# Will this change to a Trainium2 kernel pass its check?

The kernel runs 3 model parts in a row (switch, bloom560, glmedge) on the 8 cores of one Trainium2 chip. It is written with Tile and Bass and kept as a source tree under src/, which a build step joins into one file. The check builds it, runs it in the instruction-level simulator with the race detector on, and compares the outputs with a reference. The source before the change passes.

## The change

~~~diff
--- a/src/bloom560/attention.py
+++ b/src/bloom560/attention.py
@@ -1,16 +1,22 @@
+from src.bloom560.qkv import K, Q, TURNED, V, Projection
 from src.common.arena import BF
 from src.common.kernel import ACTF, ALU
 PHASES = ((0, 0), (1, 0), (0, 1), (1, 1))
 SLOTS = 4
-V = (slice(0, 128), slice(2, 130))
+ALL = (slice(0, 128), slice(2, 130))
 OWN = (slice(0, 64), slice(63, 127))
 SUM = (64, 127)
 class Phase:
-    def __init__(self, k, x, t):
-        self.k, self.x, self.t = k, x, t
+    def __init__(self, k, x, t, projections):
+        self.k, self.x, self.t, self.projections = k, x, t, projections
         self.h, self.c = PHASES[x]
         self.q, self.key = (k.a.qb2, k.a.kb2) if self.h else (k.a.qa2, k.a.ka2)
         self.tiles, self.keys = range(4 * self.c, 4 * self.c + 4), range(4 * self.c + 4)
+    def wait_for(self, *what):
+        for projection in self.projections[: self.c + 1]:
+            for m in what:
+                for counter, tick in projection.ticks[m]:
+                    counter.wait(self.k.nc.tensor, tick)
     def slot(self):
         s = self.t["s1"]
         self.t["s1"] += 1
@@ -20,6 +26,8 @@
         return s, self.k.a.bank(2 * (s % 2), 2)
     def score(self, i):
         k, a, nc = self.k, self.k.a, self.k.nc
+        if i == self.tiles[0]:
+            self.wait_for(Q, K)
         n, (s, out) = 128 * i + 128, self.slot()
         for x in range(0, n, 512):
             last = nc.tensor.matmul(out[:, x : min(n, x + 512)], self.q[:, 128 * i : 128 * i + 128], self.key[:, x : min(n, x + 512)], start=True, stop=True)
@@ -53,6 +61,7 @@
         lo = max(128 * j, 512 * c)
         n = 512 * c + 512 - lo
         if j == 0:
+            self.wait_for(TURNED)
             k.act.wait(nc.tensor, t["rows", self.x])
         if s >= 2:
             k.act.wait(nc.tensor, t["exp", s - 2])
@@ -74,7 +83,7 @@
         for i in range(first, 4 * c + 4):
             out = a.bank(6 + self.x % 2)[:, 128 * (i - 4 * c) : 128 * (i - 4 * c) + 128]
             p = a.pt2[:, s % SLOTS, 128 * (i - first) : 128 * (i - first) + 128]
-            last = nc.tensor.matmul(out, p, a.v2[:, j, V[self.h]], start=j == 0 and i == first, stop=i == j, skip_group_check=True)
+            last = nc.tensor.matmul(out, p, a.v2[:, j, ALL[self.h]], start=j == 0 and i == first, stop=i == j, skip_group_check=True)
         t["mix", s] = t["mixed", self.x] = k.pe(last)
     def finish(self):
         k, a, nc, v, dve, bank = self.k, self.k.a, self.k.nc, self.k.nc.vector, self.k.dve, 6 + self.x % 2
@@ -88,7 +97,7 @@
         k.pe.wait(nc.scalar, k.pe(last))
         mix = a.mix2[64 * self.h : 64 * self.h + 64, :, 64 * self.c : 64 * self.c + 64].rearrange("p s (b j) -> p b s j", b=2)
         self.t["sent", self.x] = k.act(nc.scalar.copy(mix, turned.rearrange("p (b s j) -> p b s j", b=2, s=8)))
-def beside(one, two):
+def beside(one, two, steps={}, tail=()):
     todo = [] if two is None else list(two.keys)
     behind = None
     for i in range(4):
@@ -100,26 +109,35 @@
             if behind is not None:
                 two.mix(behind)
             behind = j
+        if i in steps:
+            steps[i]()
     if one is not None:
         one.terms()
+    if tail:
+        tail[0]()
     if two is not None:
         two.mix(behind)
     if one is not None:
         one.rows()
+    if tail:
+        tail[1]()
     if two is not None:
         two.finish()
-def attention(k, project):
-    nc, t = k.nc, {"s1": 0, "s2": 0}
-    phases = [Phase(k, x, t) for x in range(4)]
-    def wait(ticks):
-        for counter, tick in ticks.values():
-            counter.wait(nc.tensor, tick)
-    wait(project(0))
-    beside(phases[0], None)
-    beside(phases[1], phases[0])
-    phases[1].slot(), phases[1].slot()
-    wait(project(1))
-    beside(phases[2], phases[1])
+def attention(k, loads):
+    t = {"s1": 0, "s2": 0}
+    one, two = Projection(k, 0, (0, 1, 3, 5)), Projection(k, 1, (3, 1, 6, 6))
+    phases = [Phase(k, x, t, (one, two)) for x in range(4)]
+    one.project(K)
+    one.project(Q)
+    one.project(V)
+    beside(phases[0], None, steps={3: one.turn})
+    def keys():
+        two.project(K, one.ticks[K])
+        k.pe.wait(k.nc.sync, k.pe.n)
+        loads()
+    beside(phases[1], phases[0], tail=(keys, lambda: two.project(Q, one.ticks[V])))
+    free = lambda: [(k.act, t["sent", 0])]
+    beside(phases[2], phases[1], steps={1: lambda: two.project(V, free()), 2: two.turn})
     beside(phases[3], phases[2])
     beside(None, phases[3])
 
--- a/src/bloom560/qkv.py
+++ b/src/bloom560/qkv.py
@@ -1,29 +1,32 @@
 from src.bloom560.config import KIN
 from src.common.arena import BF
 from src.common.kernel import ACTF, ALU, chain
-def project(k, c):
-    nc, a, pe, v, s = k.nc, k.a, k.pe, k.nc.vector, k.nc.scalar
-    z = (a.zall2_1 if c else a.zall2_0)[:].rearrange("p r k (b j) -> p k b r j", b=2)
-    cols, t = slice(512 * c, 512 * c + 512), {}
-    ticks = {}
-    for m in (1, 0, 2):
-        bank = a.bank(m)
-        ticks[m] = pe(chain(nc, bank.rearrange("p (b r j) -> p b r j", b=2, r=8), ((a.wqkv2[:, i, m, :], z[:, i, :, :, :]) for i in range(KIN))))
-        rows_a, rows_b = slice(0, 64), slice(64, 128)
-        pe.wait(s, ticks[m])
-        if m == 2:
-            vt_tick = k.act(s.activation(a.vt2[:, cols], bank, ACTF.Identity, bias=a.bias2[:, 2:3]))
-            continue
-        pe.wait(v, ticks[m])
-        tile_a, tile_b, bias, scale = (a.ka2, a.kb2, a.bias2[:, 1:2], 1.0) if m else (a.qa2, a.qb2, a.bias2[:, 0:1], 0.125)
-        first = a.bias2[rows_a, 1:2] if m else a.bias2[rows_a, 3:4]
-        t["kq"[m == 0] + "a"] = k.act, k.act(s.activation(tile_a[rows_a, cols], bank[rows_a, :], ACTF.Identity, bias=first, scale=scale))
-        t["kq"[m == 0] + "b"] = k.dve, k.dve(v.tensor_scalar(tile_b[rows_b, cols], bank[rows_b, :], bias[rows_b, :], scale, op0=ALU.add, op1=ALU.mult))
-    k.act.wait(nc.tensor, vt_tick)
-    vt = a.bank(3, dtype=BF)[:, 0:512]
-    for i in range(4):
-        last = nc.tensor.transpose(vt[:, 128 * i : 128 * i + 128], a.vt2[:, 512 * c + 128 * i : 512 * c + 128 * i + 128], a.ident[:])
-    pe.wait(s, pe(last))
-    t["v"] = k.act, k.act(s.copy(a.v2[:, 4 * c : 4 * c + 4, :].rearrange("p i (h e) -> p i h e", h=2)[:, :, :, 0:64], vt.rearrange("p (i h e) -> p i h e", i=4, h=2)))
-    return t
+Q, K, V, TURNED = range(4)
+class Projection:
+    def __init__(self, k, c, banks):
+        self.k, self.c, self.banks, self.ticks = k, c, banks, {}
+    def project(self, m, free=()):
+        k, a, c, nc, v, s = self.k, self.k.a, self.c, self.k.nc, self.k.nc.vector, self.k.nc.scalar
+        z = (a.zall2_1 if c else a.zall2_0)[:].rearrange("p r k (b j) -> p k b r j", b=2)
+        for counter, tick in free:
+            counter.wait(nc.tensor, tick)
+        cols, bank, head_a, head_b = slice(512 * c, 512 * c + 512), a.bank(self.banks[m]), slice(0, 64), slice(64, 128)
+        k.pe.wait(s, k.pe(chain(nc, bank.rearrange("p (b r j) -> p b r j", b=2, r=8), ((a.wqkv2[:, i, m, :], z[:, i, :, :, :]) for i in range(KIN)))))
+        if m == V:
+            self.ticks[V] = [(k.act, k.act(s.activation(a.vt2[:, cols], bank, ACTF.Identity, bias=a.bias2[:, 2:3])))]
+            return
+        k.pe.wait(v, k.pe.n)
+        tile_a, tile_b, scale, bias_a = (a.ka2, a.kb2, 1.0, a.bias2[:, 1:2]) if m == K else (a.qa2, a.qb2, 0.125, a.bias2[:, 3:4])
+        one = k.act(s.activation(tile_a[head_a, cols], bank[head_a, :], ACTF.Identity, bias=bias_a[head_a, :], scale=scale))
+        two = k.dve(v.tensor_scalar(tile_b[head_b, cols], bank[head_b, :], a.bias2[head_b, m : m + 1], scale, op0=ALU.add, op1=ALU.mult))
+        self.ticks[m] = [(k.act, one), (k.dve, two)]
+    def turn(self):
+        k, a, c, nc = self.k, self.k.a, self.c, self.k.nc
+        k.act.wait(nc.tensor, self.ticks[V][0][1])
+        vt = a.bank(self.banks[TURNED], dtype=BF)[:, 0:512]
+        for i in range(4):
+            last = nc.tensor.transpose(vt[:, 128 * i : 128 * i + 128], a.vt2[:, 512 * c + 128 * i : 512 * c + 128 * i + 128], a.ident[:])
+        k.pe.wait(nc.scalar, k.pe(last))
+        out = a.v2[:, 4 * c : 4 * c + 4, :].rearrange("p i (h e) -> p i h e", h=2)[:, :, :, 0:64]
+        self.ticks[TURNED] = [(k.act, k.act(nc.scalar.copy(out, vt.rearrange("p (i h e) -> p i h e", i=4, h=2))))]
 
--- a/src/bloom560/sections.py
+++ b/src/bloom560/sections.py
@@ -1,4 +1,4 @@
-from src.bloom560 import attention, front, load, mlp, outproj, prepare, qkv
+from src.bloom560 import attention, front, load, mlp, outproj, prepare
 from src.common.norm import LN_EXP
 from src.common.order import finished, section
 from src.common.warm import warm
@@ -19,7 +19,6 @@
         finished(k, k.dve, "z2t")
         prepare.pad(k)
 def attend(k):
-    nc = k.nc
     with section(
         k, "bloom_attention",
         pe="ps ident wqkv2 zall2_0 zall2_1 vt2 qa2 qb2 ka2 kb2 cc2 future pt2 v2 nat2 zeros",
@@ -28,25 +27,21 @@
         pool="strip3 odd3",
     ):
         glm_front.constants(k)
-        def project(c):
-            ticks = qkv.project(k, c)
-            if c:
-                k.pe.wait(nc.sync, k.pe.n)
-                load.load_up(k, (2, 7))
-                load.load_row_biases(k)
-                load.load_down(k, range(2, 5))
-            return ticks
-        warm(k, 3, 20)
-        attention.attention(k, project)
+        def loads():
+            load.load_up(k, (2, 7))
+            load.load_row_biases(k)
+            load.load_down(k, range(2, 6))
+        warm(k, 3, 16)
+        attention.attention(k, loads)
 def feed(k):
     nc = k.nc
     with section(
         k, "bloom_mlp",
         pe="ps zeros ones brow2 ident y0b got2 wo2 z3 h3t hid2 y1b odd3h " + " ".join(f"wu2_{i} wd2_{i}" for i in range(8)),
         act="ps mv2 shift2 z3 h3t gm2f bm2f hid2 cols y1b r3",
-        dve="ps st2 mv2 shift2 z3 h3t gm2f bm2f y1b junk3 r3 odd3 odd3r odd3h x4own strip3 own3 g3 g3f w3g w3u",
+        dve="ps st2 mv2 shift2 z3 h3t gm2f bm2f y1b junk3 r3 odd3 odd3r odd3h strip3 own3 g3 g3f w3g w3u",
     ):
-        late = load.load_down(k, (5, 6, 7))
+        late = load.load_down(k, (6, 7))
         gain = glm_load.load_gain(k)
         warm(k, 2, 12)
         ticks = outproj.project(k)
@@ -58,7 +53,10 @@
         k.pe.wait(nc.sync, k.pe.n)
         glm_load.load_down(k)
         nc.scalar.preload_act_table_set(LN_EXP)
-        glm_mlp.fold(k, loaded)
+        glm_mlp.fold(k, loaded, "gate", range(8))
+        glm_mlp.fold(k, loaded, "up", range(4))
         done = mlp.down(k, gelu, late)
         glm_front.turn(k, *glm_front.round_rows(k, done))
+        finished(k, k.dve, "x4own")
+        glm_mlp.fold(k, loaded, "up", range(4, 8))
 
--- a/src/common/exchange.py
+++ b/src/common/exchange.py
@@ -8,10 +8,14 @@
             inc = cc.remote_dma_broadcast_einops(out, in_, remote_sem=sem, local_sem=cc.sems[-1], **pattern)
             cc.wait_inc(sem, inc, acquire=[out])
             cc.wait_inc(cc.sems[-1], k.nc.gpsimd.remote_dma_broadcast_local_sem_inc, acquire_for_writing=[in_], block_collective=True)
-def to_rank0(k, tile, every, place, store):
+def on_rank0(k, work):
+    for arm in k.tc.SwitchCoreId([mybir.EngineType.SP], n=128):
+        if arm.logical % 8 == 0:
+            work()
+def to_rank0(k, tile, every, place):
     tc = k.tc
     with tc.collective(replica_groups=CORES, shared_outs=[every], sems=1, stream="outputs") as cc:
-        for arm in tc.SwitchCoreId([mybir.EngineType.Pool, mybir.EngineType.SP], n=128):
+        for arm in tc.SwitchCoreId([mybir.EngineType.Pool], n=128):
             rank = arm.logical % 8
             if rank:
                 peer = get_cc_xor_peer_info(arm.logical, rank, node_id_4=arm.node_id_4)
@@ -21,23 +25,23 @@
             cc.wait_entry_barrier(synchronizes=[])
             masks = [get_cc_xor_peer_info(arm.logical ^ r, r, node_id_4=arm.node_id_4).peer_dma_mask for r in range(1, 8)]
             cc.wait_inc(cc.sems[0], sum(mask.bit_count() for mask in masks), acquire=[every])
-            store()
 def rows_to_rank0(k, tile, every, out):
     sync, n = k.nc.sync, tile.shape[1]
     through_hbm = every is None
-    every = every if every is not None else k.nc.dram_tensor(f"{tile.display_name}_all", [8, 128, n], BF)
+    every = k.nc.dram_tensor(f"{tile.display_name}_all", [8, 128, n], BF) if through_hbm else every
     rows = out[:, :].rearrange("(b r j) f -> b j r f", b=4, r=8)
+    sync.dma_start(out=rows[:, :, 0, :], in_=tile[:])
     def store():
         for b in range(4):
-            sync.dma_start(out=rows[b, :, 0, :], in_=tile[32 * b : 32 * b + 32, :])
             part = every[1:, 32 * b : 32 * b + 32, :].rearrange("r j f -> j r f") if through_hbm else every[32 * b : 32 * b + 32, 1:, :]
             sync.dma_start(out=rows[b, :, 1:, :], in_=part)
-    place = (lambda rank: every[rank, :, :]) if through_hbm else (lambda rank: every[:, rank, :])
-    to_rank0(k, tile, every[:, :, :], place, store)
+    to_rank0(k, tile, every[:, :, :], (lambda rank: every[rank, :, :]) if through_hbm else (lambda rank: every[:, rank, :]))
+    return store
 def columns_to_rank0(k, tile, every, out):
     n = tile.shape[1]
     def store():
         k.nc.sync.dma_start(out=out[:, 0:n], in_=tile[:])
         k.nc.sync.dma_start(out=out[:, n:], in_=every[:, 1:, :].rearrange("p r f -> p (r f)"))
-    to_rank0(k, tile, every[:], lambda rank: every[:, rank, :], store)
+    to_rank0(k, tile, every[:], lambda rank: every[:, rank, :])
+    on_rank0(k, store)
 
--- a/src/glmedge/mlp.py
+++ b/src/glmedge/mlp.py
@@ -1,20 +1,21 @@
 from src.common.kernel import ACTF, ALU
 from src.glmedge.config import FT, KT
 BANKS = (0, 1, 2, 7)
-def fold(k, loaded):
+def fold(k, loaded, name, tiles):
     a, v, dve = k.a, k.nc.vector, k.dve
-    for ticket in loaded["g"]:
+    if "g" in loaded:
+        for ticket in loaded.pop("g"):
+            v.wait_ge(*ticket)
+        dve.wait(v, dve(v.tensor_copy(a.g3f[:], a.g3[:])))
+    for ticket in loaded.pop(name, ()):
         v.wait_ge(*ticket)
-    dve.wait(v, dve(v.tensor_copy(a.g3f[:], a.g3[:])))
-    for w, name in ((a.w3g, "gate"), (a.w3u, "up")):
-        for ticket in loaded[name]:
-            v.wait_ge(*ticket)
-        for t in range(KT):
-            last = v.tensor_scalar_mul(w[:, 0, t, :], w[:, 0, t, :], a.g3f[:, 0, t : t + 1])
-        dve.wait(v, dve(last))
-        for t in range(KT):
-            last = v.scalar_tensor_tensor(w[:, 0, t, :], w[:, 1, t, :], a.g3f[:, 1, t : t + 1], w[:, 0, t, :], op0=ALU.mult, op1=ALU.add)
-        dve(last)
+    w = a.w3g if name == "gate" else a.w3u
+    for t in tiles:
+        last = v.tensor_scalar_mul(w[:, 0, t, :], w[:, 0, t, :], a.g3f[:, 0, t : t + 1])
+    dve.wait(v, dve(last))
+    for t in tiles:
+        last = v.scalar_tensor_tensor(w[:, 0, t, :], w[:, 1, t, :], a.g3f[:, 1, t : t + 1], w[:, 0, t, :], op0=ALU.mult, op1=ALU.add)
+    dve(last)
 def gate_up(k):
     nc, a, pe, v, s, dve, act = k.nc, k.a, k.pe, k.nc.vector, k.nc.scalar, k.dve, k.act
     hid = a.hid3[:].rearrange("p m t -> p (m t)")
--- a/src/schedule.py
+++ b/src/schedule.py
@@ -1,5 +1,5 @@
 from src.bloom560 import sections as bloom
-from src.common.exchange import columns_to_rank0, exchange, rows_to_rank0
+from src.common.exchange import columns_to_rank0, exchange, on_rank0, rows_to_rank0
 from src.glmedge import sections as glm
 from src.switch import sections as switch
 HEADS, ROWS = "R p S t -> S p R t", "R (S j) a f -> S (R j) a f"
@@ -16,10 +16,11 @@
         exchange(k, [(out[:], a.z2t[:, c, :, :]) for c, out in enumerate((a.zall2_0, a.zall2_1))], repeat="R p k t -> S p R k t")
         bloom.attend(k)
         exchange(k, [(a.got2[:], a.mix2[:])], rearrange=HEADS)
-        rows_to_rank0(k, a.y0b, None, k.outs[0])
+        store_y0 = rows_to_rank0(k, a.y0b, None, k.outs[0])
         bloom.feed(k)
         exchange(k, [(a.x4[:], a.x4own[:])], repeat="R p k m -> S p R k m")
-        rows_to_rank0(k, a.y1b, a.y1all, k.outs[1])
+        store_y1 = rows_to_rank0(k, a.y1b, a.y1all, k.outs[1])
+        on_rank0(k, lambda: (store_y0(), store_y1()))
         glm.feed(k)
         exchange(k, [(a.parts3[:], a.part3[:])], rearrange="R p S f -> S p R f")
         glm.finish(k)
~~~

## Review

The diff reorders the projections inside the attention phases and hands PSUM banks (0, 1, 3, 5) and (3, 1, 6, 6) to them. This look reads lines 1 to 80 of the old attention.py: which banks do score, the second pass, mix and finish use, and which waits guard each bank?

~~~text
$ cat -n src/bloom560/attention.py | sed -n '1,80p'
1	from src.common.arena import BF
2	from src.common.kernel import ACTF, ALU
3	PHASES = ((0, 0), (1, 0), (0, 1), (1, 1))
4	SLOTS = 4
5	V = (slice(0, 128), slice(2, 130))
6	OWN = (slice(0, 64), slice(63, 127))
7	SUM = (64, 127)
8	class Phase:
9	    def __init__(self, k, x, t):
10	        self.k, self.x, self.t = k, x, t
11	        self.h, self.c = PHASES[x]
12	        self.q, self.key = (k.a.qb2, k.a.kb2) if self.h else (k.a.qa2, k.a.ka2)
13	        self.tiles, self.keys = range(4 * self.c, 4 * self.c + 4), range(4 * self.c + 4)
14	    def slot(self):
15	        s = self.t["s1"]
16	        self.t["s1"] += 1
17	        if ("read", s - 2) in self.t:
18	            counter, tick = self.t["read", s - 2]
19	            counter.wait(self.k.nc.tensor, tick)
20	        return s, self.k.a.bank(2 * (s % 2), 2)
21	    def score(self, i):
22	        k, a, nc = self.k, self.k.a, self.k.nc
23	        n, (s, out) = 128 * i + 128, self.slot()
24	        for x in range(0, n, 512):
25	            last = nc.tensor.matmul(out[:, x : min(n, x + 512)], self.q[:, 128 * i : 128 * i + 128], self.key[:, x : min(n, x + 512)], start=True, stop=True)
26	        k.pe.wait(nc.vector, k.pe(last))
27	        self.t["read", s] = k.dve, k.dve(nc.vector.tensor_tensor_reduce(
28	            out=out[:, 0:n], in0=out[:, 0:n], in1=a.alibi2[:, self.h, 1024 - n : 1024], scale=-1.0, scalar=3.0e38,
29	            op0=ALU.add, op1=ALU.min, accum_out=a.negm2[:, self.h, i : i + 1],
30	        ))
31	    def terms(self):
32	        a, v, h, dve = self.k.a, self.k.nc.vector, self.h, self.k.dve
33	        own = slice(self.tiles[0], self.tiles[-1] + 1)
34	        dve.wait(v, dve.n)
35	        dve.wait(v, dve(v.tensor_tensor(a.negm2[:, h, own], a.negm2[:, h, own], a.slr2[:, h, own], op=ALU.subtract)))
36	        dve.wait(v, dve(v.tensor_copy(a.cc2[:, h, own, 0], a.negm2[:, h, own])))
37	        self.t["terms", self.x] = dve(v.tensor_tensor(a.cc2[:, h, own, 1], a.negm2[:, h, own], a.cc2[:, h, own, 0], op=ALU.subtract))
38	    def rows(self):
39	        k, a, nc = self.k, self.k.a, self.k.nc
40	        k.dve.wait(nc.tensor, self.t["terms", self.x])
41	        s, out = self.slot()
42	        for i in self.tiles:
43	            last = nc.tensor.matmul(out[0:2, 128 * (i % 4) : 128 * (i % 4) + 128], a.cc2[:, self.h, i, :], a.ident[:], start=True, stop=True)
44	        k.pe.wait(nc.scalar, k.pe(last))
45	        at = 0 if self.h else 64
46	        tick = k.act(nc.scalar.copy(self.q[at : at + 2, 512 * self.c : 512 * self.c + 512], out[0:2, 0:512]))
47	        self.t["read", s] = k.act, tick
48	        self.t["rows", self.x] = tick
49	    def weigh(self, j):
50	        k, a, nc, t, c = self.k, self.k.a, self.k.nc, self.t, self.c
51	        s = t["s2"]
52	        t["s2"] += 1
53	        lo = max(128 * j, 512 * c)
54	        n = 512 * c + 512 - lo
55	        if j == 0:
56	            k.act.wait(nc.tensor, t["rows", self.x])
57	        if s >= 2:
58	            k.act.wait(nc.tensor, t["exp", s - 2])
59	        out, diagonal = a.bank(4 + s % 2)[:, 0:n], 128 * j >= 512 * c
60	        last = nc.tensor.matmul(out, self.key[:, 128 * j : 128 * j + 128], self.q[:, lo : lo + n], start=True, stop=not diagonal)
61	        if diagonal:
62	            last = nc.tensor.matmul(out[:, 0:128], a.ident[:], a.future[:], start=False, stop=True)
63	        k.pe.wait(nc.scalar, k.pe(last))
64	        if s >= SLOTS:
65	            k.pe.wait(nc.scalar, t["mix", s - SLOTS])
66	        t["exp", s] = k.act(nc.scalar.activation(a.pt2[:, s % SLOTS, 0:n], out, ACTF.Exp, bias=a.slr2[:, self.h, j : j + 1]))
67	        self.t[self.x, j] = s
68	    def mix(self, j):
69	        k, a, nc, t, c = self.k, self.k.a, self.k.nc, self.t, self.c
70	        s, first = t[self.x, j], max(j, 4 * c)
71	        if j == 0 and self.x >= 2:
72	            k.act.wait(nc.tensor, t["sent", self.x - 2])
73	        k.act.wait(nc.tensor, t["exp", s])
74	        for i in range(first, 4 * c + 4):
75	            out = a.bank(6 + self.x % 2)[:, 128 * (i - 4 * c) : 128 * (i - 4 * c) + 128]
76	            p = a.pt2[:, s % SLOTS, 128 * (i - first) : 128 * (i - first) + 128]
77	            last = nc.tensor.matmul(out, p, a.v2[:, j, V[self.h]], start=j == 0 and i == first, stop=i == j, skip_group_check=True)
78	        t["mix", s] = t["mixed", self.x] = k.pe(last)
79	    def finish(self):
80	        k, a, nc, v, dve, bank = self.k, self.k.a, self.k.nc, self.k.nc.vector, self.k.dve, 6 + self.x % 2
~~~

Score slots use banks 0-1 and 2-3, and c=0 scores span at most 512 columns, so banks 1 and 3 stay free there; weigh uses 4-5, mix 6-7. Open hazards: bank reuse, weight loads issued after the K projection while wqkv2 and zall2_1 are still read, wd2_5 loaded earlier, the sync queue order, and the fold/x4own order. Where are wqkv2, zall2, wu2 and wd2 placed and used?

~~~text
$ grep -rnE 'wqkv2|zall2|wu2|wd2' src
src/bloom560/sections.py:25:        pe="ps ident wqkv2 zall2_0 zall2_1 vt2 qa2 qb2 ka2 kb2 cc2 future pt2 v2 nat2 zeros",
src/bloom560/sections.py:45:        pe="ps zeros ones brow2 ident y0b got2 wo2 z3 h3t hid2 y1b odd3h " + " ".join(f"wu2_{i} wd2_{i}" for i in range(8)),
src/bloom560/mlp.py:16:                w = getattr(a, f"wu2_{t}")
src/bloom560/mlp.py:32:            w = getattr(a, f"wd2_{m // 4}")
src/bloom560/plan.py:3:    **{f"wd2_{c}": (WD2 + 8192 * c, [4, 1024], BF) for c in range(8)},
src/bloom560/plan.py:4:    **{f"wu2_{c}": (WU2 + 8192 * c, [4096], BF) for c in range(8)},
src/bloom560/plan.py:6:    **stack(WQ2, ("wraw2", [3, 6, 128], BF), ("wqkv2", [6, 3, 128], BF), end=A0),
src/bloom560/plan.py:14:    **stack(A0 + 22_016, ("zall2_0", [8, 6, 64], BF), ("zall2_1", [8, 6, 64], BF), ("mix2", [8, 128], BF), ("got2", [8, 128], BF)),
src/bloom560/prepare.py:43:            out = a.wqkv2[0:43, t - 1, :, :]
src/bloom560/prepare.py:46:            scaled = act(s.activation(a.wqkv2[:, t, :, :], a.wraw2[:, :, t, :], ACTF.Copy, scale=a.ga2f[:, t : t + 1]))
src/bloom560/load.py:28:        tile = getattr(k.a, f"wu2_{c}")
src/bloom560/load.py:32:    tiles = {c: getattr(k.a, f"wd2_{c}") for c in chunks}
src/bloom560/qkv.py:6:    z = (a.zall2_1 if c else a.zall2_0)[:].rearrange("p r k (b j) -> p k b r j", b=2)
src/bloom560/qkv.py:11:        ticks[m] = pe(chain(nc, bank.rearrange("p (b r j) -> p b r j", b=2, r=8), ((a.wqkv2[:, i, m, :], z[:, i, :, :, :]) for i in range(KIN))))
src/switch/sections.py:87:        act="ps gm1f hc relu1 eo back wraw2 ga2f wqkv2",
src/switch/sections.py:88:        dve="ps gm1f hc relu1 hid1 eo back alibi2 slope2 slr2 counti ga2 gx2 gm2 bm2 ga2f gx2f gm2f bm2f wqkv2 wext2",
src/schedule.py:16:        exchange(k, [(out[:], a.z2t[:, c, :, :]) for c, out in enumerate((a.zall2_0, a.zall2_1))], repeat="R p k t -> S p R k t")
~~~

The grep places wqkv2 in the stack from WQ2 in src/bloom560/plan.py:6, zall2 in the stack at A0 + 22_016 on line 14, and wd2_c and wu2_c at 8192-byte steps from WD2 and WU2 on lines 3-4. This look reads the whole plan: do wu2_2, wu2_7 and wd2_2 to wd2_5 meet wqkv2, zall2_1 or another attention tile?

~~~text
$ cat -n src/bloom560/plan.py | sed -n '1,60p'
1	from src.common.arena import A0, BF, F32, W0, WD2, WO2, WQ2, WU2, stack
2	PLAN = {
3	    **{f"wd2_{c}": (WD2 + 8192 * c, [4, 1024], BF) for c in range(8)},
4	    **{f"wu2_{c}": (WU2 + 8192 * c, [4096], BF) for c in range(8)},
5	    **stack(WO2, ("wo2", [8, 1024], BF)),
6	    **stack(WQ2, ("wraw2", [3, 6, 128], BF), ("wqkv2", [6, 3, 128], BF), end=A0),
7	    **stack(WU2 + 16_384, ("wext2", [3, 6, 128], BF), end=WU2 + 21_504),
8	    **stack(W0 + 57_344, ("alibi2", [2, 1024], F32), end=WU2),
9	    **stack(
10	        A0,
11	        ("y0b", [768], BF), ("z2", [768], BF), ("z2t", [2, 6, 64], BF), ("qa2", [1024], BF), ("ka2", [1024], BF), ("qb2", [1024], BF), ("kb2", [1024], BF),
12	        ("vt2", [1024], BF), ("v2", [8, 130], BF), ("pt2", [4, 512], BF), ("nat2", [4, 64], BF), end=A0 + 22_016,
13	    ),
14	    **stack(A0 + 22_016, ("zall2_0", [8, 6, 64], BF), ("zall2_1", [8, 6, 64], BF), ("mix2", [8, 128], BF), ("got2", [8, 128], BF)),
15	    **stack(A0 + 22_016, ("hid2", [32, 128], BF), ("h3t", [8, 128], BF), ("z3", [1024], BF)),
16	    **stack(A0 + 38_944, ("y1b", [1024], BF), ("brow2", [2, 1024], BF), end=A0 + 45_088),
17	    **stack(
18	        A0 + 47_136,
19	        ("slope2", [2], BF), ("ga2", [6], BF), ("ba2", [6], BF), ("gx2", [6], BF), ("bx2", [6], BF), ("ga2f", [6], F32), ("gx2f", [6], F32),
20	        ("gm2", [8], BF), ("bm2", [8], BF), ("gm2f", [8], F32), ("bm2f", [8], F32), ("slr2", [2, 8], F32), ("negm2", [2, 8], F32),
21	        ("cc2", [2, 8, 2], BF), ("rec2", [8], F32), ("bias2", [4], F32), ("st2", [4, 6], F32), ("mv2", [2], F32), ("shift2", [1], F32), end=A0 + 48_160,
22	    ),
23	}
~~~

The plan's offsets are given in names such as WD2, WU2, WQ2 and A0, which the grep over src showed without their values. This look searches the tree for their definitions: what numbers stand behind the names?

~~~text
$ grep -rnE '\b(WD2|WU2|WQ2|A0)\b' src
src/bloom560/plan.py:1:from src.common.arena import A0, BF, F32, W0, WD2, WO2, WQ2, WU2, stack
src/bloom560/plan.py:3:    **{f"wd2_{c}": (WD2 + 8192 * c, [4, 1024], BF) for c in range(8)},
src/bloom560/plan.py:4:    **{f"wu2_{c}": (WU2 + 8192 * c, [4096], BF) for c in range(8)},
src/bloom560/plan.py:6:    **stack(WQ2, ("wraw2", [3, 6, 128], BF), ("wqkv2", [6, 3, 128], BF), end=A0),
src/bloom560/plan.py:7:    **stack(WU2 + 16_384, ("wext2", [3, 6, 128], BF), end=WU2 + 21_504),
src/bloom560/plan.py:8:    **stack(W0 + 57_344, ("alibi2", [2, 1024], F32), end=WU2),
src/bloom560/plan.py:10:        A0,
src/bloom560/plan.py:12:        ("vt2", [1024], BF), ("v2", [8, 130], BF), ("pt2", [4, 512], BF), ("nat2", [4, 64], BF), end=A0 + 22_016,
src/bloom560/plan.py:14:    **stack(A0 + 22_016, ("zall2_0", [8, 6, 64], BF), ("zall2_1", [8, 6, 64], BF), ("mix2", [8, 128], BF), ("got2", [8, 128], BF)),
src/bloom560/plan.py:15:    **stack(A0 + 22_016, ("hid2", [32, 128], BF), ("h3t", [8, 128], BF), ("z3", [1024], BF)),
src/bloom560/plan.py:16:    **stack(A0 + 38_944, ("y1b", [1024], BF), ("brow2", [2, 1024], BF), end=A0 + 45_088),
src/bloom560/plan.py:18:        A0 + 47_136,
src/bloom560/plan.py:21:        ("cc2", [2, 8, 2], BF), ("rec2", [8], F32), ("bias2", [4], F32), ("st2", [4, 6], F32), ("mv2", [2], F32), ("shift2", [1], F32), end=A0 + 48_160,
src/switch/plan.py:1:from src.common.arena import A0, BF, F32, I32, WD2, WU2, stack
src/switch/plan.py:3:E0 = WD2
src/switch/plan.py:4:N0 = WU2 + 37_376
src/switch/plan.py:6:    **stack(E0, ("w_e_gate", [6, 1536], BF), ("w_e_up", [6, 1536], BF), ("w_e_down", [12, 768], BF), end=WU2),
src/switch/plan.py:7:    **stack(N0, ("w_raw", [3, 6, 192], BF), ("w_qkv", [6, 3, 128], BF), ("wo1", [8, 768], BF), end=WU2 + 65_536),
src/switch/plan.py:8:    **stack(WU2 + 28_672, ("xo", [768], BF)),
src/switch/plan.py:9:    **stack(WU2 + 30_720, ("bias_a", [1920], BF), ("bias_b", [1408], BF), end=N0),
src/switch/plan.py:10:    **stack(A0, ("x1all", [8, 768], BF), ("h1t", [6, 1024], BF)),
src/switch/plan.py:11:    **stack(WU2 + 24_576, ("rb1", [1024], F32)),
src/switch/plan.py:12:    **stack(A0, ("s1", [2, 1024], F32), ("p1", [2, 1024], BF), ("pt1", [2, 1024], BF), ("nat1", [4, 64], BF)),
src/switch/plan.py:13:    **stack(A0 + 24_576, ("qa1", [1024], BF), ("k1", [1024], BF), ("v1", [8, 2, 65], BF), ("qb1", [512], BF), ("mix1", [8, 128], BF), ("got1", [8, 128], BF)),
src/switch/plan.py:15:        A0 + 35_872,
src/switch/plan.py:19:    **stack(WU2 + 21_504, ("junk_v", [768], BF), ("junk_s", [768], BF)),
src/switch/plan.py:21:        A0,
src/switch/plan.py:23:        ("back", [2, 768], BF), ("relu1", [2, SLOTS], F32), end=A0 + 22_016,
src/switch/plan.py:26:        A0 + 48_160,
src/switch/plan.py:27:        ("r1", [8], F32), ("r1h", [8], BF), ("r1l", [8], BF), ("negm1", [12], F32), ("rec1", [4], F32), ("rr", [8], F32), ("rhl", [2], BF), end=A0 + 48_640,
src/switch/plan.py:31:    WU2 + 61_184,
src/switch/plan.py:37:    ("rank", [8], F32), ("val", [2, 2], F32), ("nrow", [2], F32), ("nrowb", [2], BF), ("cnt", [64], F32), ("selg", [2, 128], BF), ("ncmax", [12], F32), ("flag", [2], I32), end=WU2 + 65_536,
src/common/arena.py:6:WD2, WU2, WO2, WQ2 = 0, 65_536, 131_072, 147_456
src/common/arena.py:7:A0 = 158_208
src/glmedge/plan.py:1:from src.common.arena import A0, BF, F32, WO2, WU2, stack
src/glmedge/plan.py:3:    **stack(WO2, ("w3g", [2, 8, 768], BF), ("w3u", [2, 8, 768], BF), end=A0 + 22_016),
src/glmedge/plan.py:4:    **stack(WU2, ("wd3", [6, 2048], BF)),
src/glmedge/plan.py:5:    **stack(A0 + 22_016, ("part3", [8, 256], BF), ("parts3", [8, 256], BF)),
src/glmedge/plan.py:6:    **stack(WU2 + 24_576, ("y2all", [8, 256], BF), ("y1all", [8, 1024], BF)),
src/glmedge/plan.py:7:    **stack(A0 + 30_208, ("hid3", [6, 128], BF), ("gate3", [768], F32), ("y2b", [256], BF), ("junk3", [512], BF), ("x4own", [8, 16], BF), end=A0 + 38_400),
(44 lines in all)
~~~

With WD2=0, WU2=65_536 and A0=158_208, wqkv2 begins at 152_064 and zall2_1 at 186_368, above the end of wu2_7 at 65_536+8*8192=131_072 and of wd2_5 at 49_152, so the early wu2 and wd2 loads miss both. This look reads src/common/arena.py, named in those results: what are W0 and bank()?

~~~text
$ cat -n src/common/arena.py | sed -n '1,70p'
1	from concourse import mybir
2	BF, F32, I32 = mybir.dt.bfloat16, mybir.dt.float32, mybir.dt.int32
3	SIZE = {BF: 2, F32: 4, I32: 4}
4	BYTES = 210_944
5	W0 = 0
6	WD2, WU2, WO2, WQ2 = 0, 65_536, 131_072, 147_456
7	A0 = 158_208
8	C0 = 206_848
9	def nbytes(free, dtype):
10	    n = SIZE[dtype]
11	    for x in free:
12	        n *= x
13	    return n
14	class Arena:
15	    def __init__(self, tc, *plans):
16	        nc = tc.nc
17	        nc.alloc_sbuf_tensor("arena", [128, BYTES], mybir.dt.uint8)
18	        base = nc.sbuf_base - BYTES
19	        self.plan = {}
20	        for plan in plans:
21	            for name, (offset, free, dtype) in plan.items():
22	                assert name not in self.plan and offset % 32 == 0 and offset + nbytes(free, dtype) <= BYTES, name
23	                self.plan[name] = (offset, free, dtype)
24	                setattr(self, name, nc.alloc_sbuf_tensor_at(name, [128, *free], dtype, offset=base + offset))
25	        self.ps = nc.alloc_psum_tensor("ps", [128, 4096], F32)
26	    def bank(self, b, n=1, dtype=F32):
27	        view = self.ps[:, 512 * b : 512 * (b + n)]
28	        return view if dtype == F32 else view.bitcast(dtype)
29	def stack(base, *items, end=BYTES):
30	    plan, at = {}, base
31	    for name, free, dtype in items:
32	        plan[name] = (at, free, dtype)
33	        at += -(-nbytes(free, dtype) // 32) * 32
34	    assert at <= end, (items[-1][0], at, end)
35	    return plan
~~~

The plan lists the tiles but not the order of the phases, and the first look ended at line 80 of attention.py. This look reads the rest: which bank takes the turned output of finish, in what order does beside issue score, weigh, mix, rows and finish, and what stood around the old projections?

~~~text
$ cat -n src/bloom560/attention.py | sed -n '79,130p'
79	    def finish(self):
80	        k, a, nc, v, dve, bank = self.k, self.k.a, self.k.nc, self.k.nc.vector, self.k.dve, 6 + self.x % 2
81	        out = a.bank(bank).rearrange("p (u e) -> p u e", u=4)
82	        k.pe.wait(v, self.t["mixed", self.x])
83	        dve.wait(v, dve(v.reciprocal(a.rec2[:, 0:4], out[:, :, SUM[self.h]])))
84	        dve.wait(nc.tensor, dve(v.tensor_tensor(a.nat2[:], out[:, :, OWN[self.h]], a.rec2[:, 0:4].unsqueeze(2).broadcast_to([128, 4, 64]), op=ALU.mult)))
85	        turned = a.bank(bank, dtype=BF)[0:64, 0:512]
86	        for u in range(4):
87	            last = nc.tensor.transpose(turned[:, 128 * u : 128 * u + 128], a.nat2[:, u, :], a.ident[:])
88	        k.pe.wait(nc.scalar, k.pe(last))
89	        mix = a.mix2[64 * self.h : 64 * self.h + 64, :, 64 * self.c : 64 * self.c + 64].rearrange("p s (b j) -> p b s j", b=2)
90	        self.t["sent", self.x] = k.act(nc.scalar.copy(mix, turned.rearrange("p (b s j) -> p b s j", b=2, s=8)))
91	def beside(one, two):
92	    todo = [] if two is None else list(two.keys)
93	    behind = None
94	    for i in range(4):
95	        if one is not None:
96	            one.score(one.tiles[i])
97	        for _ in range(-(-len(todo) // (4 - i))):
98	            j = todo.pop(0)
99	            two.weigh(j)
100	            if behind is not None:
101	                two.mix(behind)
102	            behind = j
103	    if one is not None:
104	        one.terms()
105	    if two is not None:
106	        two.mix(behind)
107	    if one is not None:
108	        one.rows()
109	    if two is not None:
110	        two.finish()
111	def attention(k, project):
112	    nc, t = k.nc, {"s1": 0, "s2": 0}
113	    phases = [Phase(k, x, t) for x in range(4)]
114	    def wait(ticks):
115	        for counter, tick in ticks.values():
116	            counter.wait(nc.tensor, tick)
117	    wait(project(0))
118	    beside(phases[0], None)
119	    beside(phases[1], phases[0])
120	    phases[1].slot(), phases[1].slot()
121	    wait(project(1))
122	    beside(phases[2], phases[1])
123	    beside(phases[3], phases[2])
124	    beside(None, phases[3])
~~~

Bank 6 belongs to phase 0 and is freed by tick sent 0, which the V projection waits on; phase 1 uses bank 7. No c=0 score reaches bank 1, and wait_for(Q, K) covers banks 1 and 3 before slots 10 and 11. The weight loads remain: which ticket and waits does src/bloom560/load.py give load_up, load_down and load_row_biases?

~~~text
$ cat -n src/bloom560/load.py | sed -n '1,60p'
1	from src.common import columns
2	from src.common.kernel import src
3	def load_qkv(k, zeros):
4	    st, a, ins = k.stream, k.a, k.ins
5	    k.pool.wait(k.nc.sync, zeros)
6	    for i, name in enumerate("qkv"):
7	        w = ins[f"bloom560_w_{name}"]
8	        st.load(a.wraw2, a.wraw2[:, i, :, :], w[0:768, :].rearrange("(p k) c -> p k c", p=128))
9	        st.load(a.wext2, a.wext2[0:42, i, :, :], w[768:1020, :].rearrange("(p k) c -> p k c", p=42))
10	        st.load(a.wext2, a.wext2[42:43, i, 0:4, :], w[1020:1024, :].rearrange("(p k) c -> p k c", p=1))
11	    for ext, name in ((a.gx2, "bloom560_g_a"), (a.bx2, "bloom560_b_a")):
12	        columns.direct(k, ext, name, 6, first=768, rows=42)
13	        st.load(ext, ext[42:43, 0:4], ins[name][1020:1024].rearrange("(p k) -> p k", p=1))
14	def load_vectors(k):
15	    st, a, ins = k.stream, k.a, k.ins
16	    for tile, name in ((a.ga2, "bloom560_g_a"), (a.ba2, "bloom560_b_a")):
17	        columns.direct(k, tile, name, 6)
18	    for tile, name in ((a.gm2, "bloom560_g_m"), (a.bm2, "bloom560_b_m")):
19	        columns.direct(k, tile, name, 8)
20	    st.load(a.slope2, a.slope2[:], src(ins["bloom560_slope"], 0, (0, 128), (1, 2)))
21	def load_out_projection(k):
22	    w = k.ins["bloom560_w_o"][:, :].rearrange("(k p) c -> p k c", p=128)
23	    for i in range(0, 8, 4):
24	        k.stream.load(k.a.wo2, k.a.wo2[:, i : i + 4, :], w[:, i : i + 4, :])
25	def load_up(k, chunks):
26	    w = k.ins["bloom560_w_up"][:, :].rearrange("(p k) f -> p k f", p=128)
27	    for c in chunks:
28	        tile = getattr(k.a, f"wu2_{c}")
29	        k.stream.load(tile, tile[:], w[:, c, :])
30	def load_down(k, chunks):
31	    w = k.ins["bloom560_w_down"][:, :].rearrange("(c k p) f -> c p k f", p=128, k=4)
32	    tiles = {c: getattr(k.a, f"wd2_{c}") for c in chunks}
33	    return {c: k.stream.load(tile, tile[:], w[c, :, :, :]) for c, tile in tiles.items()}
34	def load_row_biases(k):
35	    for i, name in enumerate(("b_o", "b_down")):
36	        k.stream.load(k.a.brow2, k.a.brow2[0:1, i, :], k.ins[f"bloom560_{name}"][:].unsqueeze(0))
~~~

Besides load.py, whose lines answer for the tickets, the diff turns on section and finished, which src/bloom560/sections.py imports from src/common/order.py. This look reads that file: what does entering or leaving a section wait on, and what does finished release?

~~~text
$ cat -n src/common/order.py | sed -n '1,70p'
1	from contextlib import contextmanager
2	class Counter:
3	    def __init__(self, tc, name, engine):
4	        self.sem, self.engine, self.n = tc.alloc_semaphore(name), engine, 0
5	        self.seen = {}
6	    def __call__(self, ins, by=1):
7	        ins.then_inc(self.sem, by)
8	        self.n += by
9	        return self.n
10	    def wait(self, engine, tick):
11	        if tick > self.seen.get(engine, 0):
12	            engine.wait_ge(self.sem, tick)
13	            self.seen[engine] = tick
14	    def reset(self):
15	        self.n, self.seen = 0, {}
16	def finished(k, counter, *names):
17	    k.early.setdefault((counter.sem, counter.n), []).extend(getattr(k.a, x)[:] for x in names)
18	@contextmanager
19	def section(k, name, **uses):
20	    counters = dict(pe=k.pe, act=k.act, dve=k.dve, pool=k.pool)
21	    for c in counters.values():
22	        c.reset()
23	    k.stream.reset()
24	    k.early, done = {}, {}
25	    with k.tc.tile_critical(name=name, done=done):
26	        yield
27	        for which, names in uses.items():
28	            c = counters[which]
29	            assert c.n, (name, which)
30	            done.setdefault((c.sem, c.n), []).extend(getattr(k.a, x)[:] for x in names.split())
31	        for key, tensors in (*k.early.items(), *k.stream.done.items()):
32	            done.setdefault(key, []).extend(tensors)
~~~

load.py passes loads through k.stream.load with tickets; order.py:25-32 hands each tile to its counter at section end, and finished adds an early key for x4own. In attend, load_up takes chunks 2 and 7 only. Next, who writes or reads x4own, takes the late tickets, uses SwitchCoreId, and calls fold, to_rank0 or sync.dma_start in src?

~~~text
$ grep -rnE 'x4own|\blate\b|SwitchCoreId|to_rank0|sync\.dma_start|fold\(|loaded|y1all|finished\(|def stream|class Stream|def load\(' src
src/bloom560/sections.py:19:        finished(k, k.dve, "z2t")
src/bloom560/sections.py:47:        dve="ps st2 mv2 shift2 z3 h3t gm2f bm2f y1b junk3 r3 odd3 odd3r odd3h x4own strip3 own3 g3 g3f w3g w3u",
src/bloom560/sections.py:49:        late = load.load_down(k, (5, 6, 7))
src/bloom560/sections.py:54:        loaded = glm_load.load_gate_up(k) | {"g": gain}
src/bloom560/sections.py:61:        glm_mlp.fold(k, loaded)
src/bloom560/sections.py:62:        done = mlp.down(k, gelu, late)
src/bloom560/mlp.py:23:def down(k, ticks, late):
src/bloom560/mlp.py:30:            if lo == 0 and m % 4 == 0 and m // 4 in late:
src/bloom560/mlp.py:31:                nc.tensor.wait_ge(*late[m // 4])
src/switch/sections.py:19:        early, late = constants.build(k)
src/switch/sections.py:58:        constants.build_rows(k, late)
src/switch/sections.py:68:        ready = [(k.dve, read), (k.act, v1), (k.pool, late)]
src/schedule.py:2:from src.common.exchange import columns_to_rank0, exchange, rows_to_rank0
src/schedule.py:19:        rows_to_rank0(k, a.y0b, None, k.outs[0])
src/schedule.py:21:        exchange(k, [(a.x4[:], a.x4own[:])], repeat="R p k m -> S p R k m")
src/schedule.py:22:        rows_to_rank0(k, a.y1b, a.y1all, k.outs[1])
src/schedule.py:26:        columns_to_rank0(k, a.y2b, a.y2all, k.outs[2])
src/common/stream.py:2:class Stream:
src/common/stream.py:9:    def load(self, tensor, out, in_):
src/common/order.py:16:def finished(k, counter, *names):
src/common/constants.py:37:    late = pool(g.iota(a.counti[:, 0:1], pattern=[[0, 1]], base=0, channel_multiplier=1))
src/common/constants.py:38:    return early, late
src/common/constants.py:39:def build_rows(k, late):
src/common/constants.py:41:    k.pool.wait(v, late)
src/common/exchange.py:11:def to_rank0(k, tile, every, place, store):
src/common/exchange.py:14:        for arm in tc.SwitchCoreId([mybir.EngineType.Pool, mybir.EngineType.SP], n=128):
src/common/exchange.py:25:def rows_to_rank0(k, tile, every, out):
src/common/exchange.py:32:            sync.dma_start(out=rows[b, :, 0, :], in_=tile[32 * b : 32 * b + 32, :])
src/common/exchange.py:34:            sync.dma_start(out=rows[b, :, 1:, :], in_=part)
src/common/exchange.py:36:    to_rank0(k, tile, every[:, :, :], place, store)
src/common/exchange.py:37:def columns_to_rank0(k, tile, every, out):
src/common/exchange.py:40:        k.nc.sync.dma_start(out=out[:, 0:n], in_=tile[:])
src/common/exchange.py:41:        k.nc.sync.dma_start(out=out[:, n:], in_=every[:, 1:, :].rearrange("p r f -> p (r f)"))
src/common/exchange.py:42:    to_rank0(k, tile, every[:], lambda rank: every[:, rank, :], store)
src/build.py:83:        """scopes: the local names of the enclosing functions; top: whether n runs when the module is loaded."""
src/build.py:158:def load(name):
src/build.py:175:    def needs(a, b, seen):  # whether loading a needs b loaded first
src/glmedge/mlp.py:4:def fold(k, loaded):
src/glmedge/mlp.py:6:    for ticket in loaded["g"]:
src/glmedge/mlp.py:10:        for ticket in loaded[name]:
(43 lines in all)
~~~

src/bloom560/mlp.py:30 asks for membership in late, so dropping chunk 5 causes no failed lookup there; the 40-line limit cut off the x4own writer. Two library rules decide the new stores: does dma_start accept the [4,32,768] output with the [128,768] tile, and what does SwitchCoreId on SP alone, outside a collective, do with DMAs and tile waits?

~~~text
$ grep -rnE 'def SwitchCoreId|def dma_start|def Switch|def _check_dma|assert.*(out|in_)\.(shape|size|num_elem)|def dma_shapes|x4own|SwitchCoreId\(' lib/concourse
(library or docs, not printed)
~~~

The early release of x4own in feed still needs its writer: which engine writes x4own last in glmedge, and is that instruction counted before finished(k, k.dve, "x4own")?

~~~text
$ grep -rnE 'x4own|def turn|def round_rows|k?\.?dve\(|return |transpose\(' src/glmedge/front.py
11:    return pool(g.affine_select(out=a.odd3[:], in_=a.odd3[:], pattern=[[-2, 16]], compare_op=ALU.not_equal, fill=1.0, base=-1, channel_multiplier=1))
13:    return k.dve(k.nc.vector.tensor_copy(k.a.own3[:], k.a.strip3[:, bass.ds(112 - k.pid * 16, 128)]))
14:def round_rows(k, done):
18:    one = dve(v.tensor_copy(a.y1b[:, lo:mid], a.ps[:, lo:mid]))
20:    dve(mean_square(nc, v, a.junk3[:], a.y1b[:, lo:mid], R, a.r3[:, 0:1]))
25:    dve.wait(v, dve(mean_square(nc, v, a.junk3[:], a.y1b[:, mid:hi], R, a.r3[:, 1:2])))
26:    dve.wait(s, dve(v.tensor_scalar(a.r3[:, 0:1], a.r3[:, 0:1], a.r3[:, 1:2], EPS, op0=ALU.add, op1=ALU.add)))
28:    return one, two, act(s.activation(a.r3[:, 0:1], a.r3[:, 0:1], ACTF.Exp, scale=-0.5))
29:def turn(k, one, two, rstd):
32:    dve.wait(v, dve(v.tensor_scalar_mul(a.odd3r[:], a.odd3[:], a.r3[:, 0:1])))
33:    dve.wait(v, dve(v.tensor_copy(a.odd3h[:, 0, :], a.odd3r[:])))
34:    dve.wait(nc.tensor, dve(v.tensor_tensor(a.odd3h[:, 1, :], a.odd3r[:], a.odd3h[:, 0, :], op=ALU.subtract)))
41:    dve(v.tensor_copy(a.x4own[:], out[:, 0:128].rearrange("p (k j) -> p k j", k=KT)))
~~~

Beyond the x4own writer, the stores moved out of the collective stay open. The library grep pointed to lib/concourse/tile.py:2608 for Switch and line 2623 for SwitchCoreId. This look reads there: which engines take part, and what happens to DMAs and tile waits inside an arm that is outside any collective?

~~~text
$ cat -n lib/concourse/tile.py | sed -n '2605,2680p'
(library or docs, not printed)
~~~

glmedge/front.py:41 writes x4own by a counted DVE copy as the last of turn's matches, so the early key covers that copy; the later use printed so far is the exchange at src/schedule.py:21, after feed. By the docstring at tile.py:2643-2645 the listed engines go into the arms and the rest pass them by; on_rank0 lists SP alone. Still open: dma_start's shape rule for [4,32,768] against [128,768]. Which result does the check give?

## Verdict

1. The change spreads the Q, K, V projections over the attention phases, issues weight loads earlier, splits fold, releases x4own early and takes the output stores out of the collectives: the own-row stores of outputs 0 and 1 are issued outside any arm, the others in SP-only arms of rank 0.
2. PSUM, heaviest risk. Before, two dummy slots came ahead of project(1), and one common wait on its ticks came after it. Now K uses bank 1 and Q bank 3; c=0 scores span at most 512 columns (attention.py:20-25), hence banks 0 or 2. Their old readers are waited by one.ticks[K] and one.ticks[V]. score(4) waits Q and K of both projections before slots 10 and 11 take banks 0-3.
3. V and its transposes use bank 6, which phase 0 frees at sent 0 (lines 81-90); phase 1 mixes in bank 7. Bank 5 is safe through wait_for(TURNED) at j=0, before weigh s=1.
4. Loads now precede the Q and V matmuls. wu2_2, wu2_7 and wd2_2 to wd2_5 end at or below 131_072; wqkv2 starts at 152_064, zall2_1 at 186_368. brow2 starts at A0+40_992, beyond got2's end at A0+38_400. No live tile of these is hit.
5. mlp.py:30 tests membership in late, so no lookup fails when chunk 5 leaves it; the order comes from attend's done, where order.py:31-32 lists the load of wd2_5, so Tile adds the wait in feed.
6. x4own is written by the DVE copy at front.py:41, counted before finished; the later fold touches g3f and w3u.
7. The own-row stores of outputs 0 and 1 stand outside any arm; the other stores run in SP-only arms. Open: dma_start's acceptance of [4,32,768] from [128,768], and whether Tile orders the delayed store after Pool's acquire; both likely hold.

Forecast: passes.

## The check

~~~text
tile_stack_switch_bloom560_glmedge.py: 38 modules, 1520 lines
Relative error of output 0 in the simulator: 4.050e-03
Relative error of output 1 in the simulator: 6.750e-03
Relative error of output 2 in the simulator: 8.001e-03
1 passed
~~~

## What the pass rests on

The check passed, so dma_start took the [4,32,768] and [128,768] pair. Of the waits added, the one on sent 0 looks doubled: mix(0) of phase 1 waits on a later ACT exp tick before the V projection is issued. What happens when score loses its wait on the Q and K ticks instead?

The call wait_for(Q, K) before the first score of a phase holds the tensor engine until ACT and DVE have copied the projections out of PSUM into qa2, qb2, ka2 and kb2. Slot 0 has no earlier read tick, and the V projection adds no wait on ACT or DVE. Without the call, the first score of phase 0 reads qa2 and ka2 and overwrites bank 0 with no order against the ACT copies and the DVE read of that bank, so the kernel should fail with a data race.

~~~diff
--- a/src/bloom560/attention.py
+++ b/src/bloom560/attention.py
@@ -26,8 +26,6 @@
         return s, self.k.a.bank(2 * (s % 2), 2)
     def score(self, i):
         k, a, nc = self.k, self.k.a, self.k.nc
-        if i == self.tiles[0]:
-            self.wait_for(Q, K)
         n, (s, out) = 128 * i + 128, self.slot()
         for x in range(0, n, 512):
             last = nc.tensor.matmul(out[:, x : min(n, x + 512)], self.q[:, 128 * i : 128 * i + 128], self.key[:, x : min(n, x + 512)], start=True, stop=True)
~~~

Data race: the build should succeed, and the race detector likely raises RaceCondition between a tensor engine matmul of the first score in phase 0 and the ACT or DVE instruction on bank 0, qa2 or ka2.

~~~text
tile_stack_switch_bloom560_glmedge.py: 38 modules, 1518 lines
E   concourse.bass_interp.WorkerRaceCondition: Worker process crashed during simulation: 1 (exit code 1), 2 (exit code 1), 3 (exit code 1), 4 (exit code 1), 5 (exit code 1), 6 (exit code 1), 7 (exit code 1), 8 (exit code 1)
E   Worker 1 raised bass_rust.RaceCondition: Single-core race (core 0)
E   READ(timed_kernel/ka2_195) without proper synchronization with prior op WRITE(timed_kernel/ka2_195) which is Activation instruction #88, but this READ is only synchronized with Activation instructions through #87.
E   Prior Instruction I-1788 : ACT Activation wait:S[DMAHOSTGEN2_88]>=16 out=[dt.bfloat16@timed_kernel/ka2_195_set:[[1024, 64], [1, 512]]] in=[dt.float32@ps_set+512:[[4096, 64], [1, 512]], dt.float32@timed_kernel/bias2_226_set+1:[[4, 64], [1, 1]], 1, 0] func=ActivationFunctionType.Identity  update:S[act]++1 layer=timed_kernel
E   Current Instruction I-1808 :  PE Matmult out=[dt.float32@ps_set:[[4096, 128], [1, 128]]] in=[dt.bfloat16@timed_kernel/ka2_195_set:[[1024, 128], [1, 128]], dt.bfloat16@timed_kernel/qa2_194_set:[[1024, 128], [1, 128]]] start_tensor_calc=True stop_tensor_calc=True tile_size=(128, 128) tile_position=(0, 0)  update:S[pe]++1 layer=timed_kernel
E   Prior WRITE AP: PhysicalAccessPattern(ap=[[1024, 64], [1, 512]], offset=0, dtype=dt.bfloat16, dynamic_ap_info=None, memref='timed_kernel/ka2_195', memsetref='timed_kernel/ka2_195_set', shape_register=None, bass_ap=None)
E   Current READ AP: PhysicalAccessPattern(ap=[[1024, 128], [1, 128]], offset=0, dtype=dt.bfloat16, dynamic_ap_info=None, memref='timed_kernel/ka2_195', memsetref='timed_kernel/ka2_195_set', shape_register=None, bass_ap=None)
E   Shadow view of prior WRITE:1110
E   Shadow view of current READ:1130
E   Prior Instruction Traceback:
E     File "test_sim_stack_switch_bloom560_glmedge.py", line 1161, in test_tile_stack_switch_bloom560_glmedge
E       _rtest()
E     File "test_sim_stack_switch_bloom560_glmedge.py", line 867, in test_tile_stack_switch_bloom560_glmedge
E       _ret = tile_stack_switch_bloom560_glmedge_kernel(tc, ins, outs)
E     File "src/main.py:29, in tile_stack_switch_bloom560_glmedge_kernel
E       schedule__run(k)
E     File "src/schedule.py:17, in schedule__run
E       bloom560_sections__attend(k)
E     File "src/bloom560/sections.py:35, in bloom560_sections__attend
E       bloom560_attention__attention(k, loads)
E     File "src/bloom560/attention.py:128, in bloom560_attention__attention
E       one.project(bloom560_qkv__K)
E     File "src/bloom560/qkv.py:20, in project
E       one = k.act(s.activation(tile_a[head_a, cols], bank[head_a, :], common_kernel__ACTF.Identity, bias=bias_a[head_a, :], scale=scale))
E   Current Instruction Traceback:
E     File "test_sim_stack_switch_bloom560_glmedge.py", line 1161, in test_tile_stack_switch_bloom560_glmedge
E       _rtest()
E     File "test_sim_stack_switch_bloom560_glmedge.py", line 867, in test_tile_stack_switch_bloom560_glmedge
E       _ret = tile_stack_switch_bloom560_glmedge_kernel(tc, ins, outs)
E     File "src/main.py:29, in tile_stack_switch_bloom560_glmedge_kernel
E       schedule__run(k)
E     File "src/schedule.py:17, in schedule__run
E       bloom560_sections__attend(k)
E     File "src/bloom560/sections.py:35, in bloom560_sections__attend
E       bloom560_attention__attention(k, loads)
E     File "src/bloom560/attention.py:131, in bloom560_attention__attention
E       bloom560_attention__beside(phases[0], None, steps={3: one.turn})
E     File "src/bloom560/attention.py:103, in bloom560_attention__beside
E       one.score(one.tiles[i])
E     File "src/bloom560/attention.py:31, in score
E       last = nc.tensor.matmul(out[:, x : min(n, x + 512)], self.q[:, 128 * i : 128 * i + 128], self.key[:, x : min(n, x + 512)], start=True, stop=True)
E   caused by RuntimeError: in instruction I-1808: OpDebugInfo(OpDebugInfoData { op_name: None, tensorizer_id: None, filename: Some("tile_stack_switch_bloom560_glmedge.py"), lineno: Some(256), bass_funcname: Some("bloom560_attention__Phase.score"), kernel_name: Some("test_tile_stack_switch_bloom560_glmedge:timed_kernel"), 
E   (The other workers' errors are in this exception's `raised`, and on stderr.)
1 failed
~~~

## Why

In src/bloom560/attention.py, Phase.score calls wait_for(Q, K) before a phase's first score, so the tensor engine waits for the ACT and DVE ticks recorded in src/bloom560/qkv.py. The changed kernel passed with that call. Without it, worker 1 raised RaceCondition: the first score's matmul read ka2 with no order after the ACT write from one.project(K). That run removed the wait from all four phases and stopped at phase 0, so it does not isolate the waits for the second projection. Nor do the runs isolate the choice of banks, the earlier weight loads, the early release of x4own or the moved stores. In these runs, scores held when the tensor engine waited for the copies of Q and K before reading them, and the first score raced when that wait was gone.

Read before the verdict: src/bloom560/attention.py:1-80, src/bloom560/plan.py:1-60, src/common/arena.py:1-70, src/bloom560/attention.py:79-130, src/bloom560/load.py:1-60, src/common/order.py:1-70, lib/concourse/tile.py:2605-2680.
